# Will this change to a Trainium2 kernel pass its check?

The kernel runs 3 model parts in a row (pe, gru, lumina) on the 8 cores of one Trainium2 chip. It is written with Tile and Bass and kept as a source tree under src/, which a build step joins into one file. The check builds it, runs it in the instruction-level simulator with the race detector on, and compares the outputs with a reference. The source before the change passes.

## The change

~~~diff
--- a/src/pe/layer.py
+++ b/src/pe/layer.py
@@ -27,8 +27,8 @@
     loads = start(k)
     loads.x[TILES - 1].done(k.sp)
     up, down = load.up_weights(k), load.down_weights(k)
-    k.stream.each(load.output_weights(k), 4, 1)
-    k.stream.each(up[:6], 4, 2)
+    for key, out, in_ in (*load.output_weights(k), *up[:6]):
+        k.stream.push(key, out, in_)
     projected, s = first.run(k, loads)
     k.pe.after(k.act, projected.tables)
     k.cols = vectors.turn(k, loads.late, project.BANK_SPARE)
@@ -41,9 +41,8 @@
         k.pool.after(k.dve, projected.turns[2, 0].raw)
         k.sp.after(k.pool, k.pool.mark(nc.gpsimd.memset(sb.pe_xo[:, 1], 0.0)))
         load.own_rows(k, loads.own)
-        k.stream.each(lumina_load.mod_weights(k), 4, 1)
-        k.stream.each(up[6:], 4, 2)
-        k.stream.each(down[:4], 3, 1)
+        for key, out, in_ in (*lumina_load.mod_weights(k), *up[6:], *down[:2]):
+            k.stream.push(key, out, in_)
     projected.late[1] = load_behind_projections
     def after_maxes():
         own.append(output.Own(k, loads.own, s.narrow.read[s.narrow.count - 1]))
@@ -57,7 +56,7 @@
     own, read = own
     k.pe.after(k.dve, read)
     k.x.arrived(k.sp, "mix2")
-    k.stream.each(down[4:], 3, 1, [(k.pe, k.mod)])
+    k.stream.each(down[2:], 4, 1, [(k.pe, k.mod)])
     h2 = output.run(k, own.mark, lambda count: warm(k, banks.of("warm_wo"), count))
     tables.use(k, tables.GELU)
     mod.send(k, read, h2)
~~~

## Review

The change replaces five calls of k.stream.each by pushes and moves the split of the down weights. Where are stream, each and push defined and who calls them in src/?

~~~text
$ grep -rnE 'stream|def each|def push' src
src/main.py:6:from src.common.stream import Stream
src/main.py:18:        self.stream, self.x = Stream(tc, self.sp), Exchange(tc, nc)
src/pe/output.py:30:        k.stream.wait(k.pe, f"w_o{i}")
src/pe/layer.py:30:    k.stream.each(load.output_weights(k), 4, 1)
src/pe/layer.py:31:    k.stream.each(up[:6], 4, 2)
src/pe/layer.py:44:        k.stream.each(lumina_load.mod_weights(k), 4, 1)
src/pe/layer.py:45:        k.stream.each(up[6:], 4, 2)
src/pe/layer.py:46:        k.stream.each(down[:4], 3, 1)
src/pe/layer.py:60:    k.stream.each(down[4:], 3, 1, [(k.pe, k.mod)])
src/pe/mlp.py:15:            k.stream.wait(k.pe, f"w_up{j // 4}")
src/pe/mlp.py:38:                    k.stream.wait(k.pe, f"w_dn{j // 4}")
src/gru/output.py:18:            k.stream.wait(k.pe, f"g_w_o{i}")
src/gru/layer.py:9:            k.stream.push(key, out, in_, [(k.pe, mark), (k.dve, k.x2_moved)])
src/gru/state.py:49:    g.state[s] = k.dve.mark(nc.vector.stream_shuffle(sb.g_h[:, :], sb.g_hs[:, :], SWAP))
src/gru/steps.py:38:        k.stream.wait(k.pe, f"g_w_back{i}")
src/gru/steps.py:66:        k.stream.wait(k.pe, f"g_w_in{i}")
src/common/stream.py:5:        self.sems = [tc.alloc_semaphore(f"stream_{i}") for i in range(LANES)]
src/common/stream.py:8:    def push(self, key, out, in_, free=(), most=LANES):
src/common/stream.py:21:    def each(self, loads, most, chunks, free=()):
src/common/stream.py:31:        name = f"stream_{lane}"
src/lumina/output.py:13:        k.stream.wait(k.pe, f"l_w_o{i}")
src/lumina/layer.py:4:        k.stream.push(key, out, in_, [(k.pe, k.up_done[7])])
src/lumina/layer.py:7:        k.stream.pieces(key, pieces, [(k.pe, k.down_done)], 3)
src/lumina/mlp.py:11:        k.stream.wait(k.pe, key)
src/lumina/mlp.py:32:    k.stream.wait(k.pe, "l_down")
src/lumina/mod.py:21:        k.stream.wait(k.pe, f"l_mod{i}")
src/lumina/fold.py:13:            self.k.stream.wait(line, f"l_qkv{i}")
~~~

The grep showed Stream in src/common/stream.py, with push at line 8 and each at line 21. How do push, pieces, each and wait choose a lane, a semaphore and a count?

~~~text
$ cat -n src/common/stream.py | sed -n '1,60p'
1	LANES = 6
2	class Stream:
3	    def __init__(self, tc, sp):
4	        self.sp = sp
5	        self.sems = [tc.alloc_semaphore(f"stream_{i}") for i in range(LANES)]
6	        self.count = 0
7	        self.at = {}
8	    def push(self, key, out, in_, free=(), most=LANES):
9	        i, lane = self.count, self.count % LANES
10	        if i >= most:
11	            self.arrived(self.sp, i - most)
12	        for line, mark in free:
13	            self.sp.after(line, mark)
14	        self.sp.e.dma_start(out=out, in_=in_).then_inc(self.sems[lane], 16)
15	        self.at[key] = i
16	        self.count += 1
17	    def pieces(self, key, parts, free=(), most=LANES):
18	        for i, (out, in_) in enumerate(parts):
19	            self.push((key, i), out, in_, free, most)
20	        self.at[key] = self.count - 1, len(parts)
21	    def each(self, loads, most, chunks, free=()):
22	        for key, out, in_ in loads:
23	            parts = [(out[:, i : i + chunks], in_[:, i : i + chunks]) for i in range(0, out.shape[1], chunks)]
24	            self.pieces(key, parts, free, most)
25	    def wait(self, line, key):
26	        last, count = self.at[key] if isinstance(self.at[key], tuple) else (self.at[key], 1)
27	        for i in range(max(last - count + 1, last - LANES + 1), last + 1):
28	            self.arrived(line, i)
29	    def arrived(self, line, i):
30	        lane, value = i % LANES, 16 * (i // LANES + 1)
31	        name = f"stream_{lane}"
32	        if line.seen.get(name, 0) < value:
33	            line.e.wait_ge(self.sems[lane], value)
34	            line.seen[name] = value
~~~

The grep also showed the changed calls in src/pe/layer.py at lines 30, 31, 44 to 46 and 60. In what order do these calls and the waits around them stand?

~~~text
$ cat -n src/pe/layer.py | sed -n '1,80p'
1	from src.common import banks, consts, tables, vectors
2	from src.common.lines import Batch
3	from src.common.warm import warm
4	from src.gru import layer as gru_layer
5	from src.lumina import layer as lumina_layer
6	from src.lumina import load as lumina_load
7	from src.lumina import mod
8	from src.pe import attention, first, load, mlp, output, project
9	from src.pe.config import TILES
10	class Loads:
11	    def __init__(self, k):
12	        tc = k.tc
13	        self.early, self.late, self.consts, self.qkv = (Batch(tc, n) for n in ("early", "late", "consts", "qkv"))
14	        self.angles, self.own = Batch(tc, "angles"), Batch(tc, "own")
15	        self.x = [Batch(tc, f"x{t}") for t in range(TILES)]
16	def start(k):
17	    loads = Loads(k)
18	    load.x_and_weights(k, loads.x, loads.qkv)
19	    consts.load(k, loads.consts)
20	    tables.use(k, tables.GATES)
21	    vectors.load_early(k, loads.early)
22	    load.angles(k, loads.angles)
23	    vectors.load_late(k, loads.late)
24	    return loads
25	def run(k):
26	    nc, sb = k.nc, k.sb
27	    loads = start(k)
28	    loads.x[TILES - 1].done(k.sp)
29	    up, down = load.up_weights(k), load.down_weights(k)
30	    k.stream.each(load.output_weights(k), 4, 1)
31	    k.stream.each(up[:6], 4, 2)
32	    projected, s = first.run(k, loads)
33	    k.pe.after(k.act, projected.tables)
34	    k.cols = vectors.turn(k, loads.late, project.BANK_SPARE)
35	    silu = mod.condition(k, (k.pool, k.cols))
36	    own = []
37	    def load_behind_projections():
38	        k.sp.after(k.pe, projected.last)
39	        k.sp.after(k.pe, projected.turns[2, 0].turned)
40	        k.sp.after(k.dve, projected.turns[2, 0].raw)
41	        k.pool.after(k.dve, projected.turns[2, 0].raw)
42	        k.sp.after(k.pool, k.pool.mark(nc.gpsimd.memset(sb.pe_xo[:, 1], 0.0)))
43	        load.own_rows(k, loads.own)
44	        k.stream.each(lumina_load.mod_weights(k), 4, 1)
45	        k.stream.each(up[6:], 4, 2)
46	        k.stream.each(down[:4], 3, 1)
47	    projected.late[1] = load_behind_projections
48	    def after_maxes():
49	        own.append(output.Own(k, loads.own, s.narrow.read[s.narrow.count - 1]))
50	        def column(j):
51	            k.mod = mod.columns(k, silu, (j,))
52	        calls = [*(lambda j=j: column(j) for j in range(9)), lambda: own.append(mod.keep(k, k.mod))]
53	        for i, call in enumerate(own[0].calls()):
54	            calls.insert(2 * i, call)
55	        return calls
56	    attention.run(k, projected, s, after_maxes)
57	    own, read = own
58	    k.pe.after(k.dve, read)
59	    k.x.arrived(k.sp, "mix2")
60	    k.stream.each(down[4:], 3, 1, [(k.pe, k.mod)])
61	    h2 = output.run(k, own.mark, lambda count: warm(k, banks.of("warm_wo"), count))
62	    tables.use(k, tables.GELU)
63	    mod.send(k, read, h2)
64	    act, x2_mark = mlp.up(k, h2)
65	    tables.use(k, tables.GATES)
66	    for line in (k.act, k.dve):
67	        k.x.departed(line, k.x.sent)
68	    gru_layer.prefetch(k, lumina_load.projection_weights(k))
69	    lumina_layer.prefetch_early(k)
70	    k.gains = mod.gains(k)
71	    entry = gru_layer.Entry(k, gru_layer.small_loads(k, [(k.pe, k.wo_done)]))
72	    angles = lumina_layer.Angles(k)
73	    return mlp.down(k, act, x2_mark, entry.chunk), entry, angles
~~~

The reads showed one lane and one 16-count per load, push waiting for load i minus most, and down[2:4] moving behind the k.mod wait at line 60. Open hazards: reuse of bytes by loads now issued with less throttle, partial waits, DMA shapes of whole loads, lane counts, order on sp. The reads also showed that up, down and the output weights come from load in src/pe. Which tiles and source slices does src/pe/load.py give to each load?

~~~text
$ cat -n src/pe/load.py | sed -n '1,80p'
1	from concourse import bass
2	from src.pe.config import TILES
3	from src.pe.plan import DN_HEAD
4	def x_and_weights(k, tiles, weights):
5	    names = iter(enumerate(("pe_w_q", "pe_w_k", "pe_w_v")))
6	    for t in range(TILES):
7	        tiles[t].load(k.nc.sync, k.sb.pe_x[:, t], k.ins["pe_x"][t * 128 : (t + 1) * 128, :])
8	        if t in (1, 2, 3):
9	            i, name = next(names)
10	            weights.load(k.nc.sync, k.sb.w_qkv[:, i], k.ins[name][:, :].rearrange("(p k) n -> p k n", k=8))
11	def angles(k, batch):
12	    for i, name in enumerate(("pe_cos", "pe_sin")):
13	        batch.load(k.nc.sync, k.sb.pe_angn[:, i], k.ins[name][:, :].rearrange("(t p) d -> p t d", p=128))
14	def own_rows(k, batch):
15	    nc, sb = k.nc, k.sb
16	    x = k.ins["pe_x"][:, :].rearrange("(i c b) d -> c i b d", c=8, b=16)
17	    mine = x[bass.ds(k.pid, 1)]
18	    batch.load(nc.sync, sb.pe_xo[:, 0], mine[0:1, 0:8].squeeze(0))
19	    batch.load(nc.sync, sb.pe_xo[0:32, 1], mine[0:1, 8:10].squeeze(0))
20	def output_weights(k):
21	    src = k.ins["pe_w_o"][:, :].rearrange("(k p) n -> p k n", p=128)
22	    return [(f"w_o{i}", k.sb.w_o[:, 4 * i : 4 * i + 4], src[:, 4 * i : 4 * i + 4]) for i in range(2)]
23	def up_weights(k):
24	    src = k.ins["pe_w_up"][:, :].rearrange("(k p) (g n) -> p g k n", p=128, n=512)
25	    return [(f"w_up{g}", k.sb.w_up[:, g], src[:, g]) for g in range(8)]
26	def down_weights(k):
27	    src = k.ins["pe_w_down"][:, :].rearrange("(j p) n -> p j n", p=128)
28	    head = DN_HEAD // 4
29	    out = [(f"w_dn{g}", k.sb.w_dn[:, 4 * g : 4 * g + 4], src[:, 4 * g : 4 * g + 4]) for g in range(head)]
30	    for g in range(head, 8):
31	        at = 4 * g - DN_HEAD
32	        out.append((f"w_dn{g}", k.sb.w_dn_tail[:, at : at + 4], src[:, 4 * g : 4 * g + 4]))
33	    return out
~~~

The reads also showed that the mod weights come from lumina_load. Which tiles and keys does src/lumina/load.py give, and are they pairs of out and in_ of equal shape?

~~~text
$ cat -n src/lumina/load.py | sed -n '1,80p'
1	def rows(k, name):
2	    return k.ins[name][:, :].rearrange("(k p) n -> p k n", p=128)
3	def projection_weights(k):
4	    ins, sb = k.ins, k.sb
5	    q, key, v = rows(k, "lumina_w_q"), rows(k, "lumina_w_k"), rows(k, "lumina_w_v")
6	    parts = ((0, q[:, :, 0:128]), (128, key[:, :, 0:128]), (256, q[:, :, 128:192]), (320, key[:, :, 128:192]), (384, v))
7	    return [(f"l_qkv{i}", sb.l_w_qkv[:, :, at : at + src.shape[2]], src) for i, (at, src) in enumerate(parts)]
8	def output_weights(k):
9	    w, sb = k.ins["lumina_w_o"], k.sb
10	    return [("l_w_o0", sb.l_w_o[:, 0], w[0:128, :]), ("l_w_o1", sb.l_w_o[0:64, 1], w[128:192, :])]
11	def mod_weights(k):
12	    src = rows(k, "lumina_w_mod")
13	    return [(f"l_mod{i}", k.sb.l_w_mod[:, 4 * i : 4 * i + 4], src[:, 4 * i : 4 * i + 4]) for i in range(3)]
14	def mlp_weights(k):
15	    sb, out = k.sb, []
16	    for key, dst, name in (("l_gate", sb.l_w_gate, "lumina_w_gate"), ("l_up", sb.l_w_up, "lumina_w_up")):
17	        src = rows(k, name)
18	        out.append((key, [(dst[:, c], src[:, c]) for c in range(src.shape[1])]))
19	    src = rows(k, "lumina_w_down")
20	    out.append(("l_down", [(sb.l_w_down[:, c, at : at + 512], src[:, c, at : at + 512]) for c in range(src.shape[1]) for at in range(0, 1536, 512)]))
21	    return out
22	def angles(k, batch):
23	    for i, name in enumerate(("lumina_cos", "lumina_sin")):
24	        batch.load(k.nc.gpsimd, k.sb.l_angn[:, i], k.ins[name][:, :].rearrange("(t p) d -> p t d", p=128))
~~~

Both load files showed out and in_ slices of equal size for the loads of the change; w_dn_tail is indexed from 4 * g - DN_HEAD, its source from 4 * g. The bytes of w_o, w_up, w_dn and w_dn_tail are set in src/pe/plan.py. Which tiles share bytes with them, and over which phases does each live?

~~~text
$ cat -n src/pe/plan.py | sed -n '1,70p'
1	from src.common.names import BF, F32, P
2	W_QKV, W_O, W_UP, W_DN, A0 = 4096, 10240, 26624, 92160, 157696
3	X_TILES = W_DN + 45056
4	DN_HEAD = 16
5	ROWS = (
6	    ("w_qkv", W_QKV, (P, 3, 8, P), BF, "start", "qkv"),
7	    ("w_o", W_O, (P, 8, 1024), BF, "start", "wo"),
8	    ("w_up", W_UP, (P, 8, 8, 512), BF, "start", "up"),
9	    ("w_dn", W_DN, (P, DN_HEAD, 1024), BF, "start", "down"),
10	    ("w_dn_tail", W_DN + DN_HEAD * 2048, (P, 32 - DN_HEAD, 1024), BF, "up", "down"),
11	    ("pe_x", X_TILES, (P, 10, 1024), BF, "start", "qkv"),
12	    ("pe_hT", A0, (P, 8, 1280), BF, "start", "qkv"),
13	    ("pe_hn", W_DN + 32768, (P, 4, 1024), BF, "start", "qkv"),
14	    ("pe_qb", A0 + 20736, (P, 2, 2, 512), BF, "start", "qkv"),
15	    ("pe_t1", A0 + 26624, (P, 2, 512), BF, "start", "qkv"),
16	    ("pe_t2", W_DN + 40960, (P, 2, 512), BF, "start", "qkv"),
17	    ("pe_cvb", A0 + 28672, (P, P), F32, "start", "qkv"),
18	    ("pe_qa", A0 + 29184, (P, 2, 1280), BF, "start", "att"),
19	    ("pe_ka", A0 + 34304, (P, 2, 1280), BF, "start", "att"),
20	    ("pe_va", A0 + 39424, (P, 10, 256), BF, "start", "att"),
21	    ("pe_cosT", A0 + 44544, (P, 1280), BF, "start", "qkv"),
22	    ("pe_sinT", A0 + 47104, (P, 1280), BF, "start", "qkv"),
23	    ("pe_mixall", A0 + 49664, (P, 8, 160), BF, "start", "wo"),
24	    ("v_bqkv", A0 + 53504, (1, 3, P), BF, "start", "qkv"),
25	    ("pe_angn", A0 + 52224, (P, 2, 10, 32), BF, "start", "qkv"),
26	    ("pe_angx", W_DN + 43008, (P, 8, 2, 32, 2), BF, "start", "qkv"),
27	    ("pe_PT0", A0, (P, 10, 512), BF, "att", "att"),
28	    ("pe_PT1", A0 + 10240, (P, 10, 512), BF, "att", "att"),
29	    ("pe_m2", A0 + 20480, (P, 2, 4, 2), F32, "att", "att"),
30	    ("pe_m1", A0 + 20608, (P, 2, 4), BF, "att", "att"),
31	    ("pe_ln", A0 + 20672, (P, 512), F32, "att", "att"),
32	    ("pe_rl", A0 + 22720, (P, 512), F32, "att", "att"),
33	    ("pe_mix", A0 + 24768, (P, 8, 160), BF, "att", "wo"),
34	    ("pe_xo", A0 + 44544, (P, 2, 1024), BF, "att", "att"),
35	    ("pe_x2e", W_QKV, (P, 8, 160), F32, "att", "up"),
36	    ("pe_x2", A0, (P, 8, 160), F32, "up", "down"),
37	    ("pe_x2b", A0 + 5120, (P, 8, 160), BF, "wo", "wo"),
38	    ("pe_c", A0 + 7680, (P, 8, 128), F32, "wo", "wo"),
39	    ("pe_cb", A0 + 11776, (P, 8, 32), F32, "wo", "wo"),
40	    ("pe_sq", A0 + 12800, (P, 8, 160), BF, "wo", "wo"),
41	    ("pe_h2", A0 + 15360, (P, 8, 160), BF, "wo", "up"),
42	    ("pe_rstd", A0 + 17920, (P, 2, 160), F32, "wo", "wo"),
43	    ("pe_hid", A0 + 29184, (P, 32, 160), BF, "up", "down"),
44	    ("pe_y0", A0 + 19200, (P, 8, 160), BF, "down", "l_att"),
45	    ("pe_y0n", A0 + 21760, (P, 2, 1024), BF, "down", "l_qkv"),
46	)
~~~

The plan showed that w_up (26624 to 92160), w_dn head (92160 to 124928) and w_o (10240 to 26624) hold no other row of that plan. The users of w_up and w_dn stand in src/pe/mlp.py. Which waits precede the matmuls that read w_up, w_dn and w_dn_tail?

~~~text
$ cat -n src/pe/mlp.py | sed -n '1,70p'
1	from src.common import banks, vectors
2	from src.common.names import ACT, ALU, P
3	from src.pe.config import HIDDEN, KC, OWN
4	from src.pe.plan import DN_HEAD
5	HC = HIDDEN // P
6	BANKS, BANKS_DOWN, BANKS_ROWS = banks.of("up"), banks.of("down"), banks.of("rows0")
7	def up(k, ready):
8	    nc, sb = k.nc, k.sb
9	    act = {}
10	    for line, mark in ready:
11	        k.pe.after(line, mark)
12	    for j in range(HC):
13	        ps = sb.bank(BANKS[j % 8])[:, 0:OWN]
14	        if j % 4 == 0:
15	            k.stream.wait(k.pe, f"w_up{j // 4}")
16	        k.pe.after(k.act, act.get(j - 8))
17	        for c in range(KC):
18	            inst = nc.tensor.matmul(ps, lhsT=sb.w_up[:, j // 4, c, (j % 4) * P : (j % 4 + 1) * P], rhs=sb.pe_h2[:, c], start=(c == 0), stop=(c == KC - 1))
19	        k.act.after(k.pe, k.pe.mark(inst))
20	        act[j] = k.act.mark(nc.scalar.activation(out=sb.pe_hid[:, j], in_=ps, func=ACT.Gelu_apprx_tanh, bias=vectors.col(k, "pe_b_up", j), scale=1.0))
21	        if j % 4 == 3:
22	            k.up_done[j // 4] = k.pe.n
23	    bias = sb.v_bdls[:, :].unsqueeze(2).broadcast_to([P, KC, OWN])
24	    k.dve.after(*ready[-1])
25	    k.x2_moved = k.dve.mark(nc.vector.tensor_tensor(out=sb.pe_x2[:, :, :], in0=sb.pe_x2e[:, :, :], in1=bias, op=ALU.add))
26	    return act, k.x2_moved
27	def down(k, act, x2_mark, follow):
28	    nc, sb = k.nc, k.sb
29	    y = {}
30	    for m in range(KC):
31	        ps = sb.bank(BANKS_DOWN[m % 4])[:, 0:OWN]
32	        k.pe.after(k.act, act[24 + m % 4])
33	        k.pe.after(k.dve, y.get(m - 4))
34	        for j in range(HC):
35	            if m == 0:
36	                k.pe.after(k.act, act[j])
37	                if j % 4 == 0:
38	                    k.stream.wait(k.pe, f"w_dn{j // 4}")
39	            w = sb.w_dn[:, j] if j < DN_HEAD else sb.w_dn_tail[:, j - DN_HEAD]
40	            inst = nc.tensor.matmul(ps, lhsT=w[:, m * P : (m + 1) * P], rhs=sb.pe_hid[:, j], start=(j == 0), stop=(j == HC - 1))
41	        k.dve.after(k.pe, k.pe.mark(inst))
42	        k.dve.after(k.dve, x2_mark)
43	        y[m] = k.dve.mark(
44	            nc.vector.scalar_tensor_tensor(out=sb.pe_y0[:, m], in0=ps, scalar=vectors.col(k, "pe_ls_m", m), in1=sb.pe_x2[:, m], op0=ALU.mult, op1=ALU.add)
45	        )
46	        follow(m, y[m])
47	    k.down_done = k.pe.n
48	    return y
49	class RowsOf:
50	    def __init__(self, k, y):
51	        self.k, self.y = k, y
52	        self.a, self.b = k.sb.bank_bf(BANKS_ROWS[0]), k.sb.bank_bf(BANKS_ROWS[1])[0:32]
53	    def turn(self, chunks):
54	        k, sb = self.k, self.k.sb
55	        for m in chunks:
56	            k.pe.after(k.dve, self.y[m])
57	            k.nc.tensor.transpose(self.a[:, m * P : (m + 1) * P], sb.pe_y0[:, m, 0:P], sb.k_ident[:, :])
58	            inst = k.nc.tensor.transpose(self.b[:, m * P : (m + 1) * P], sb.pe_y0[:, m, P:OWN], sb.k_ident[:, :])
59	        self.turned = k.pe.mark(inst)
60	    def copy(self):
61	        k, sb = self.k, self.k.sb
62	        k.act.after(k.pe, self.turned)
63	        wide = k.act.mark(k.nc.scalar.copy(sb.pe_y0n[:, 0], self.a))
64	        return wide, k.act.mark(k.nc.scalar.copy(sb.pe_y0n[0:32, 1], self.b))
~~~

The mod weights are waited for in src/lumina/mod.py. Does each reader of l_w_mod stand behind a wait on its own key?

~~~text
$ cat -n src/lumina/mod.py | sed -n '1,60p'
1	from src.common import banks, vectors
2	from src.common.names import ACT, P
3	from src.lumina.config import GAIN_A, GAIN_M, KC, SHIFT_A
4	BANK = banks.of("mod")
5	def vector(k, which, c=0, count=1):
6	    at = KC * which + c
7	    return k.sb.l_mod[:, :, :].rearrange("p r j -> p (r j)")[:, at : at + count]
8	def condition(k, cols):
9	    nc, sb = k.nc, k.sb
10	    cond = vectors.col(k, "lumina_cond", 0, KC)
11	    k.act.after(*cols)
12	    k.pool.after(*cols)
13	    k.pool.after(k.act, k.act.mark(nc.scalar.activation(out=sb.l_th[:, :], in_=cond, func=ACT.Tanh, scale=0.5)))
14	    k.pool.chain(nc.gpsimd.tensor_mul(sb.l_c0[:, :], sb.l_th[:, :], cond))
15	    k.pool.chain(nc.gpsimd.tensor_add(sb.l_c0[:, :], sb.l_c0[:, :], cond))
16	    return k.pool.mark(nc.gpsimd.tensor_scalar_mul(sb.l_silu[:, :], sb.l_c0[:, :], 0.5))
17	def chunk(k, j, silu):
18	    nc, sb = k.nc, k.sb
19	    k.pe.after(k.pool, silu)
20	    for i in range(3):
21	        k.stream.wait(k.pe, f"l_mod{i}")
22	    for c in range(KC):
23	        inst = nc.tensor.matmul(sb.bank(BANK)[:, j : j + 1], lhsT=sb.l_w_mod[:, c, j * P : (j + 1) * P], rhs=sb.l_silu[:, c : c + 1], start=(c == 0), stop=(c == KC - 1))
24	    return inst
25	def columns(k, silu, blocks):
26	    for j in blocks:
27	        inst = chunk(k, j, silu)
28	    return k.pe.mark(inst)
29	def keep(k, mark):
30	    k.dve.after(k.pe, mark)
31	    return k.dve.mark(k.nc.vector.tensor_add(k.sb.l_modown[:, :], k.sb.bank(BANK)[:, 0:9], vectors.col(k, "lumina_b_mod", 0, 9)))
32	def send(k, read, past):
33	    for line, m in (*past, (k.dve, read)):
34	        k.pool.after(line, m)
35	    k.x.gather("mod", k.sb.l_mod[:, :, :], k.sb.l_modown[:, :])
36	def gains(k):
37	    nc, sb = k.nc, k.sb
38	    k.x.arrived(k.dve, "mod")
39	    nc.vector.tensor_copy(sb.l_sh[:, :], vector(k, SHIFT_A, 0, KC))
40	    nc.vector.tensor_scalar_add(sb.l_g1[:, :], vector(k, GAIN_A, 0, KC), 1.0)
41	    return k.dve.mark(nc.vector.tensor_scalar_add(sb.l_g2[:, :], vector(k, GAIN_M, 0, KC), 1.0))
~~~

The w_o wait is in src/pe/output.py at line 30. Which waits stand before each read of w_o?

~~~text
$ cat -n src/pe/output.py | sed -n '1,80p'
1	from src.common import banks, consts, norm, vectors
2	from src.common.names import ALU, P
3	from src.pe.config import EPS, KC, OWN, WIDTH
4	BANKS, BANK_B, BANKS_OWN, BANKS_NORM, BANKS_NORM_B = (banks.of(name) for name in ("wo", "wo_b", "own", "norm", "norm_b"))
5	A, B = slice(0, P), slice(P, OWN)
6	class Own:
7	    def __init__(self, k, batch, free):
8	        self.k = k
9	        batch.done(k.pe)
10	        k.pe.after(*free)
11	    def calls(self):
12	        return [lambda i=i: self.quarter(i) for i in range(4)]
13	    def quarter(self, i):
14	        k, nc, sb, half = self.k, self.k.nc, self.k.sb, i // 2
15	        ps = sb.bank_bf(BANKS_OWN[half])[:, 0 : 4 * OWN].rearrange("p (k t) -> p k t", k=4)
16	        for c in (2 * i, 2 * i + 1):
17	            nc.tensor.transpose(ps[:, c % 4, 0:P], sb.pe_xo[:, 0, c * P : (c + 1) * P], sb.k_ident[:, :])
18	            inst = nc.tensor.transpose(ps[:, c % 4, P:OWN], sb.pe_xo[:, 1, c * P : (c + 1) * P], sb.k_ident[:, 0:32])
19	        if i % 2:
20	            k.dve.after(k.pe, k.pe.mark(inst))
21	            k.dve.after(k.pool, k.cols)
22	            rows = slice(4 * half, 4 * half + 4)
23	            bias = sb.v_bols[:, rows].unsqueeze(2).broadcast_to([P, 4, OWN])
24	            self.mark = k.dve.mark(nc.vector.tensor_tensor(out=sb.pe_x2e[:, rows], in0=ps, in1=bias, op=ALU.add))
25	def first_tokens(k, x_mark):
26	    nc, sb = k.nc, k.sb
27	    for j in range(2):
28	        k.x.arrived(k.pe, f"mix{j}")
29	    for i in range(2):
30	        k.stream.wait(k.pe, f"w_o{i}")
31	    k.pe.after(k.dve, x_mark)
32	    k.dve.after(k.dve, x_mark)
33	    read, parts = {}, []
34	    for m in range(KC):
35	        ps = sb.bank(BANKS[m % 4])[:, 0:P]
36	        k.pe.after(k.dve, read.get(m - 4))
37	        for r in range(KC):
38	            inst = nc.tensor.matmul(ps, lhsT=sb.w_o[:, r, m * P : (m + 1) * P], rhs=sb.pe_mixall[:, r, A], start=(r == 0), stop=(r == KC - 1))
39	        k.dve.after(k.pe, k.pe.mark(inst))
40	        x = sb.pe_x2e[:, m, A]
41	        read[m] = k.dve.mark(nc.vector.scalar_tensor_tensor(out=x, in0=ps, scalar=vectors.col(k, "pe_ls_a", m), in1=x, op0=ALU.mult, op1=ALU.add))
42	        k.act.after(k.dve, read[m])
43	        parts.append((sb.pe_x2b[:, m, A], k.act, k.act.mark(nc.scalar.copy(sb.pe_x2b[:, m, A], x))))
44	    return read[KC - 1], parts
45	def last_tokens(k):
46	    nc, sb = k.nc, k.sb
47	    k.x.arrived(k.pe, "mix2")
48	    n = OWN - P
49	    ps = sb.bank(BANK_B)[:, 0 : KC * n].rearrange("p (m t) -> p m t", t=n)
50	    for m in range(KC):
51	        for r in range(KC):
52	            w = sb.w_o[:, r, m * P : (m + 1) * P]
53	            inst = nc.tensor.matmul(ps[:, m], lhsT=w, rhs=sb.pe_mixall[:, r, B], start=m + r == 0, stop=r == KC - 1, skip_group_check=True)
54	    k.wo_done = k.pe.mark(inst)
55	    k.dve.after(k.pe, k.wo_done)
56	    x, t, scale = sb.pe_x2e[:, :, B], sb.pe_cb[:, :, :], vectors.col(k, "pe_ls_a", 0, KC).unsqueeze(2).broadcast_to([P, KC, n])
57	    k.dve.chain(nc.vector.tensor_mul(t, ps, scale))
58	    mark = k.dve.mark(nc.vector.tensor_add(x, t, x))
59	    k.act.after(k.dve, mark)
60	    return mark, (k.act, k.act.mark(nc.scalar.copy(sb.pe_x2b[:, :, B], x)))
61	def run(k, x_mark, warm):
62	    sb, eps = k.sb, consts.eps(k, EPS)
63	    mark, parts = first_tokens(k, x_mark)
64	    (last_mark, rounded), ready = last_tokens(k), []
65	    first = norm.feature_norm(
66	        k, sb.pe_x2e[:, :, A], mark, parts, sb.pe_c[:, :, :], sb.pe_sq[:, :, A], sb.pe_rstd[:, 1, A], sb.pe_rstd[:, 0, A], KC, P, WIDTH,
67	        eps, BANKS_NORM, sb.pe_h2[:, :, A], lambda i: vectors.col(k, "pe_g_m", i), lambda i: vectors.col(k, "pe_b_m", i),
68	    )
69	    next(first)
70	    last = norm.short_norm(
71	        k, last_mark, sb.pe_x2e[:, :, B], sb.pe_x2b[:, :, B], rounded, sb.pe_cb[:, :, :], sb.pe_sq[:, :, B], sb.pe_rstd[:, 1, B], sb.pe_rstd[:, 0, B], KC, OWN - P,
72	        WIDTH, eps, BANKS_NORM_B, sb.pe_h2[:, :, B], vectors.col(k, "pe_g_m", 0, KC), vectors.col(k, "pe_b_m", 0, KC), lambda i, m: ready.append((k.dve, m)),
73	    )
74	    next(last)
75	    next(first)
76	    warm(3)
77	    next(last)
78	    warm(5)
79	    marks = norm.finish(first)
80	    norm.finish(last)
~~~

The reads showed that readers wait by key. Open: lane reuse at push 15, which waits 11. The rows of the other plans were not yet printed. Which rows of src/lumina place tiles, and where is l_w_mod?

~~~text
$ grep -rnE '^    \("|^[A-Z0-9_, ]+ = ' src/lumina
src/lumina/reduce.py:4:HALF = KC // 2
src/lumina/config.py:2:TOKENS, WIDTH, HIDDEN = 256, 1536, 4096
src/lumina/config.py:3:KC, XC = WIDTH // P, 6
src/lumina/config.py:4:HEADS = 3
src/lumina/config.py:5:TILES = TOKENS // P
src/lumina/config.py:6:OWN = 32
src/lumina/config.py:7:HC = HIDDEN // 8 // P
src/lumina/config.py:8:EPS = 1e-6
src/lumina/config.py:9:SCALE = 0.125
src/lumina/config.py:10:GRU_WIDTH = 768
src/lumina/config.py:11:SHIFT_A, GAIN_A, GATE_A, SHIFT_M, GAIN_M, GATE_M = range(6)
src/lumina/output.py:6:BANKS, BANKS_SUM, BANKS_NORM, BANK_SPARE = (banks.of(n) for n in ("part", "sum", "l_norm", "warm_wo2"))
src/lumina/mlp.py:6:BANKS_GATE, BANKS_UP, BANKS_DOWN, BANKS_SUM, BANKS_ROWS = (banks.of(n) for n in ("gate", "gated", "part2", "sum2", "rows2"))
src/lumina/project.py:4:BANKS, BANKS_MEAN, BANKS_V = banks.of("pack"), banks.of("mean"), banks.of("l_v")
src/lumina/plan.py:3:W0 = 68608
src/lumina/plan.py:4:V0 = 4096
src/lumina/plan.py:5:L0, L1 = A0, A0 + 29184 + 18048
src/lumina/plan.py:6:ROWS = (
src/lumina/plan.py:7:    ("l_w_qkv", W0, (P, 12, 576), BF, "down", "l_qkv"),
src/lumina/plan.py:8:    ("l_w_o", W0 + 13824, (P, 2, 1536), BF, "down", "l_wo"),
src/lumina/plan.py:9:    ("l_w_mod", W_DN + 32768, (P, 12, 1152), BF, "att", "wo"),
src/lumina/plan.py:10:    ("l_w_gate", W0 + 47616, (P, 12, 512), BF, "gru", "l_ff"),
src/lumina/plan.py:11:    ("l_w_up", W0 + 59904, (P, 12, 512), BF, "gru", "l_ff"),
src/lumina/plan.py:12:    ("l_w_down", W0 + 72192, (P, 4, 1536), BF, "gru", "l_down"),
src/lumina/plan.py:13:    ("l_silu", 3264, (P, 12), BF, "start", "wo"),
src/lumina/plan.py:14:    ("l_modown", 3296, (P, 9), F32, "start", "gru"),
src/lumina/plan.py:15:    ("l_mod", 3360, (P, 8, 9), F32, "start", "end"),
src/lumina/plan.py:16:    ("l_g1", 3648, (P, 12), F32, "start", "end"),
src/lumina/plan.py:17:    ("l_g2", 3712, (P, 12), F32, "start", "end"),
src/lumina/plan.py:18:    ("l_th", 3776, (P, 12), F32, "start", "gru"),
src/lumina/plan.py:19:    ("l_c0", 3872, (P, 12), F32, "start", "gru"),
src/lumina/plan.py:20:    ("l_nT", L0 + 1536, (P, 6, 32), BF, "l_in", "l_in"),
src/lumina/plan.py:21:    ("l_cx", L0 + 1920, (P, 6, 32), F32, "l_in", "l_in"),
src/lumina/plan.py:22:    ("l_sqx", L0 + 2688, (P, 6, 32), BF, "l_in", "l_in"),
src/lumina/plan.py:23:    ("l_rx", L0 + 3072, (P, 2, 32), F32, "l_in", "l_in"),
src/lumina/plan.py:24:    ("l_nall", L0 + 7680, (P, 8, 6, 32), BF, "up", "l_qkv"),
src/lumina/plan.py:25:    ("l_sh", 3936, (P, 12), BF, "start", "end"),
src/lumina/plan.py:26:    ("l_brow", W0 + 22272, (P, 576), BF, "gru", "l_qkv"),
src/lumina/plan.py:27:    ("l_f0", L0 + 5120, (P, 576), F32, "gru", "l_in"),
src/lumina/plan.py:28:    ("l_f1", L0 + 10752, (P, 576), F32, "gru", "l_in"),
(86 lines in all)
~~~

l_w_mod lies at W_DN + 32768, 12 times 1152 times 2 is 27648 bytes, over w_dn_tail; down[2:4] is w_dn head, so the tail still waits for k.mod. The attention run must emit the mod columns before line 60 for k.mod to mark them. Do all nine mod columns get emitted before attention.run in src/pe/attention.py returns?

~~~text
$ cat -n src/pe/attention.py | sed -n '86,145p'
86	    k.pe.after(k.pool, p.blank)
87	    k.pe.after(k.act, n.copied[TILES - 1])
88	    return State(k)
89	def run(k, p, s, after_maxes):
90	    for i in (1, 2):
91	        p.turns[i, 1].hold(k.pe)
92	    for which in range(2):
93	        k.pe.after(k.act, p.raw[2, which])
94	    k.pe.after(*s.early_ring.read[s.early_ring.count - 1])
95	    tables.use(k, tables.ATTENTION)
96	    maxes = s.maxes
97	    units = [unit for job in JOBS for unit in units_of(job)]
98	    later, last = {}, []
99	    for call in p.beside:
100	        maxes.pop(0)()
101	        call()
102	    k.pe.after(*s.wide_first.read[s.wide_first.count - 1])
103	    beside = len(maxes)
104	    for i in range(len(units) + 2 + LATER[-1]):
105	        if i < len(units):
106	            score(k, s, *units[i])
107	        if i in p.late:
108	            p.late[i]()
109	        while maxes and len(maxes) > beside - (i + 1) * beside / (len(units) - SPARE):
110	            maxes.pop(0)()
111	            if not maxes:
112	                last = after_maxes()
113	        if last:
114	            last.pop(0)()
115	        if 2 <= i < len(units) + 2:
116	            job, t, tiles = units[i - 2]
117	            k.pe.after(k.dve, p.values[2])
118	            value(k, s, job, t, tiles)
119	            if t + tiles == TILES:
120	                later[i + LATER[0]] = lambda job=job: invert(k, s, job)
121	                later[i + LATER[1]] = lambda job=job: divide(k, s, job)
122	        if i in later:
123	            later[i]()
124	    return s
~~~

attention.py showed the calls that after_maxes returns popped one per pass of the loop, and layer.py line 57 unpacks own, which after_maxes and the last of these calls fill, so k.mod is likely set by line 60; the sender of mix2 was not shown. No hazard opened by the change is seen to fire; ring depth stays unread. What does the check give?

## Verdict

1. The change sends w_o, w_up, l_mod and w_dn0-1 as one DMA each with six in flight, and moves w_dn2-3 behind mix2 and k.mod, with most 4.
2. Bytes: w_dn2-3 stay in the w_dn head, below W_DN + 32768. l_w_mod starts there and shares bytes with w_dn_tail, whose loads still wait for k.mod (layer.py 60); mod.py 20-28 puts that mark behind all l_mod waits and reads. Lines 38-40 of layer.py still guard the l_mod loads.
3. Reads: output.py 30, mod.py 21, mlp.py 15 and 38 wait by key; for these keys Stream.wait covers one load or four pieces, fewer than six lanes.
4. Counts, the weightiest risk: 2 + 6 + 3 + 2 + 2 = 15 pushes precede line 60. Push 14 waits for load 8; push 15 waits for 11, so sp skips direct waits for 9 and 10, whose lanes pushes 15 and 16 take. These are l_mod1 and l_mod2, and pe waited for both before k.mod, which push 15 awaits before its DMA. Pushes 17 to 20 reuse lanes of 11 to 14, awaited at 15 to 18.
5. Order: sp awaits mix2 before line 60 in both versions; the l_mod loads precede it, and pe first awaits w_dn2 in mlp.down. No new cycle is seen.
6. Open: DMA ring depth and the mix2 sender were not read; both likely harmless. The kernel likely passes.

Forecast: passes.

## The check

~~~text
tile_stack_pe_gru_lumina.py: 47 modules, 2155 lines
Relative error of output 0 in the simulator: 2.944e-03
Relative error of output 1 in the simulator: 4.073e-03
Relative error of output 2 in the simulator: 4.555e-03
1 passed
~~~

## What the pass rests on

The check passed on all 8 cores. The safety of the tail loads over l_w_mod rests on line 59's k.mod mark or on mix2 before it. Who sends mix2?

~~~text
$ grep -rnE 'mix\{|mix2|"mix|x\.(gather|send|arrived)|def (gather|arrived|departed)' src
src/pe/output.py:28:        k.x.arrived(k.pe, f"mix{j}")
src/pe/output.py:47:    k.x.arrived(k.pe, "mix2")
src/pe/layer.py:58:    k.x.arrived(k.sp, "mix2")
src/pe/attention.py:82:        k.x.scatter(f"mix{j}", sb.pe_mixall[:, :, own : own + each], sb.pe_mix[:, :, own : own + each])
src/schedule.py:38:        k.x.arrived(k.pool, "nall")
src/schedule.py:49:        k.x.arrived(k.pool, "att1")
src/schedule.py:55:        k.x.arrived(k.sp, "h2b")
src/common/stream.py:29:    def arrived(self, line, i):
src/common/results.py:11:        k.x.send(key, self.buf[:, at : at + n], src, repeat="R p f -> S R p f")
src/common/results.py:13:    def arrived(self, k, line):
src/common/results.py:15:            k.x.arrived(line, key)
src/common/exchange.py:14:    def gather(self, key, dst, src, behind=None):
src/common/exchange.py:18:    def arrived(self, line, key):
src/common/exchange.py:23:    def departed(self, line, sent):
src/lumina/reduce.py:21:    k.x.arrived(k.pe, f"{key}{half}")
src/lumina/output.py:34:    def gather(half, mark):
src/lumina/output.py:37:        k.x.gather(f"h2{'ab'[half]}", sb.l_h2all[:, :, chunks].rearrange("p r c t -> p r (c t)"), sb.l_h2[:, chunks].rearrange("p c t -> p (c t)"), (k.pool, "att1"))
src/lumina/mlp.py:16:            k.x.arrived(k.pe, ("h2a", "h2b")[c // 6])
src/lumina/project.py:57:    k.x.arrived(k.pe, "nall")
src/lumina/mod.py:35:    k.x.gather("mod", k.sb.l_mod[:, :, :], k.sb.l_modown[:, :])
src/lumina/mod.py:38:    k.x.arrived(k.dve, "mod")
src/lumina/enter.py:29:    k.x.gather("nall", sb.l_nall[:, :, :, :].rearrange("p r c t -> p r (c t)"), sb.l_nT[:, :, :].rearrange("p c t -> p (c t)"), (k.pool, "mod"))
~~~

The emission order of the mod columns and of the last attention units decides what mix2 implies. Which units, JOBS and LATER does src/pe/attention.py set before line 86?

~~~text
$ cat -n src/pe/attention.py | sed -n '1,80p'
1	from src.common import banks, softmax, tables
2	from src.common.names import AXIS, P
3	from src.pe.config import CHUNKS, SCALE, TILES
4	PIECES = ((0, 512), (512, 768))
5	BANKS_NARROW, BANKS_WIDE, BANKS_FIRST = banks.of("max")[:1], banks.of("max")[1:2], banks.of("max_first")[::2]
6	BANKS_SCORE, BANKS_OUT, BANKS_EARLY = banks.of("score"), banks.of("out"), banks.of("tile")
7	JOBS = [(j, h) for j in range(len(CHUNKS)) for h in range(2)]
8	SPARE = 9
9	EARLY = 2
10	LATER = (1, 3)
11	class State:
12	    def __init__(self, k):
13	        self.narrow, self.wide, self.wide_first = (softmax.Pass(slots) for slots in (BANKS_NARROW, BANKS_WIDE, BANKS_FIRST))
14	        self.score_ring, self.early_ring = softmax.Pass(BANKS_SCORE), softmax.Pass(BANKS_EARLY)
15	        self.rows, self.scored, self.weighed, self.inverse, self.divided = {}, {}, {}, {}, {}
16	        self.first, self.maxes, row = [], [], None
17	        for i, job in enumerate(JOBS):
18	            first, second, finish = max_units(k, self, job, i < EARLY)
19	            self.first += first if i < EARLY else []
20	            units = second if i < EARLY else [unit for pair in zip(first, second) for unit in pair]
21	            self.maxes += [units[0], *([row] if row else []), *units[1:]]
22	            row = finish
23	        self.maxes.append(row)
24	    def early(self, k, count):
25	        for _ in range(count):
26	            self.first.pop(0)()
27	def max_units(k, s, job, early):
28	    sb, nc = k.sb, k.nc
29	    j, h = job
30	    _, _, t0, n, _, _ = CHUNKS[j]
31	    tiles = n // P
32	    m, marks = sb.pe_m1[:, h, 0:tiles], []
33	    def unit(t, i):
34	        k0, width = PIECES[i]
35	        ring = ((s.early_ring if early else s.narrow), (s.wide if s.score_ring.count else s.wide_first))[i]
36	        softmax.max_unit(k, ring, sb.pe_qa[:, h, t0 + t * P : t0 + (t + 1) * P], sb.pe_ka[:, h], k0, width, sb.pe_m2[:, h, t, i : i + 1])
37	        if (t, i) == (tiles - 1, 1):
38	            k.dve.after(*ring.read[ring.count - 1])
39	            marks.append(k.dve.mark(nc.vector.reduce_max(out=m, in_=sb.pe_m2[:, h, 0:tiles], axis=AXIS.X)))
40	    def finish():
41	        copier = k.dve if s.score_ring.count else k.act
42	        s.rows[job] = copier, softmax.max_rows(k, m, marks[0], tiles, s.narrow, sb.pe_qa[64:65, h, t0 : t0 + n], copier)
43	    return [lambda t=t: unit(t, 0) for t in range(tiles)], [lambda t=t: unit(t, 1) for t in range(tiles)], finish
44	def units_of(job):
45	    tiles = 512 // CHUNKS[job[0]][3]
46	    return [(job, t, tiles) for t in range(0, TILES, tiles)]
47	def score(k, s, job, t, tiles):
48	    sb, (j, h) = k.sb, job
49	    _, _, t0, n, _, _ = CHUNKS[j]
50	    probs = (sb.pe_PT0, sb.pe_PT1)[h]
51	    if t == 0:
52	        k.pe.after(*s.rows[job])
53	    free = (k.pe, s.weighed.get((j - 1, h, t + tiles - 1)))
54	    keys = [sb.pe_ka[:, h, u * P : (u + 1) * P] for u in range(t, t + tiles)]
55	    s.scored[job, t] = softmax.score_unit(k, s.score_ring, sb.pe_qa[:, h, t0 : t0 + n], keys, n, SCALE, probs[:, t : t + tiles, 0:n], free)
56	def value(k, s, job, t, tiles):
57	    sb, (j, h) = k.sb, job
58	    n = CHUNKS[j][3]
59	    probs = (sb.pe_PT0, sb.pe_PT1)[h]
60	    if t == 0:
61	        k.pe.after(k.dve, s.divided.get((j - 1, h)))
62	    for u in range(t, t + tiles):
63	        s.weighed[j, h, u] = softmax.value_unit(k, sb.bank(BANKS_OUT[h])[:, 0:n], sb.pe_va[:, u, h * P : h * P + P], probs[:, u, 0:n], s.scored[job, t], u == 0, u == TILES - 1)
64	def invert(k, s, job):
65	    sb, (j, h) = k.sb, job
66	    n = CHUNKS[j][3]
67	    mine, sums = softmax.halves(h == 1)
68	    k.act.after(k.pe, s.weighed[j, h, TILES - 1])
69	    k.act.after(k.dve, s.divided.get((j - 1, h)))
70	    k.act.chain(softmax.log(k, sb.pe_ln[mine, 0:n], sb.bank(BANKS_OUT[h])[sums, 0:n]))
71	    s.inverse[job] = k.act.mark(softmax.inverse(k, sb.pe_rl[mine, 0:n], sb.pe_ln[mine, 0:n]))
72	def divide(k, s, job):
73	    sb, (j, h) = k.sb, job
74	    _, _, _, n, each, own = CHUNKS[j]
75	    mine = softmax.halves(h == 1)[0]
76	    src = sb.bank(BANKS_OUT[h])[mine, 0:n].rearrange("p (c w) -> p c w", w=each)
77	    rec = sb.pe_rl[mine, 0:n].rearrange("p (c w) -> p c w", w=each)
78	    k.dve.after(k.act, s.inverse[job])
79	    s.divided[job] = k.dve.mark(k.nc.vector.tensor_mul(sb.pe_mix[mine, :, own : own + each], src, rec))
80	    if h == 1:
~~~

attention.py line 82 scatters mix2, and its printed half stops at line 80, so its marks were not shown. The mark k.mod may be redundant if mix2 includes the core's own send. What do scatter and arrived in src/common/exchange.py wait for?

~~~text
$ cat -n src/common/exchange.py | sed -n '1,40p'
1	class Exchange:
2	    def __init__(self, tc, nc):
3	        self.tc, self.nc = tc, nc
4	        self.left, self.sent = tc.alloc_semaphore("exchange_left"), 0
5	        self.came = {}
6	    def send(self, key, dst, src, behind=None, **pattern):
7	        if behind:
8	            self.arrived(*behind)
9	        sem = self.tc.alloc_semaphore(f"came_{key}")
10	        self.nc.gpsimd.remote_dma_broadcast_einops(dst, src, sem, self.left, **pattern)
11	        self.sent += self.nc.gpsimd.remote_dma_broadcast_local_sem_inc
12	        self.came[key] = (sem, 16)
13	        return self.sent
14	    def gather(self, key, dst, src, behind=None):
15	        return self.send(key, dst, src, behind, repeat="R p f -> S p R f")
16	    def scatter(self, key, dst, src, behind=None):
17	        return self.send(key, dst, src, behind, rearrange="R p S f -> S p R f")
18	    def arrived(self, line, key):
19	        sem, value = self.came[key]
20	        if line.seen.get(key, 0) < value:
21	            line.e.wait_ge(sem, value)
22	            line.seen[key] = value
23	    def departed(self, line, sent):
24	        if line.seen.get("left", 0) < sent:
25	            line.e.wait_ge(self.left, sent)
26	            line.seen["left"] = sent
~~~

The scatter at the end of divide was cut off. Which lines wait before it, and is the pool held behind the dve mark of divide?

~~~text
$ cat -n src/pe/attention.py | sed -n '79,86p'
79	    s.divided[job] = k.dve.mark(k.nc.vector.tensor_mul(sb.pe_mix[mine, :, own : own + each], src, rec))
80	    if h == 1:
81	        k.pool.after(k.dve, s.divided[job])
82	        k.x.scatter(f"mix{j}", sb.pe_mixall[:, :, own : own + each], sb.pe_mix[:, :, own : own + each])
83	def begin(k, p, n):
84	    for which in range(2):
85	        p.turns[0, which].hold(k.pe)
86	    k.pe.after(k.pool, p.blank)
~~~

Which lines does the changed file now hold around the wait on mix2?

~~~text
$ cat -n src/pe/layer.py | sed -n '36,64p'
36	    own = []
37	    def load_behind_projections():
38	        k.sp.after(k.pe, projected.last)
39	        k.sp.after(k.pe, projected.turns[2, 0].turned)
40	        k.sp.after(k.dve, projected.turns[2, 0].raw)
41	        k.pool.after(k.dve, projected.turns[2, 0].raw)
42	        k.sp.after(k.pool, k.pool.mark(nc.gpsimd.memset(sb.pe_xo[:, 1], 0.0)))
43	        load.own_rows(k, loads.own)
44	        for key, out, in_ in (*lumina_load.mod_weights(k), *up[6:], *down[:2]):
45	            k.stream.push(key, out, in_)
46	    projected.late[1] = load_behind_projections
47	    def after_maxes():
48	        own.append(output.Own(k, loads.own, s.narrow.read[s.narrow.count - 1]))
49	        def column(j):
50	            k.mod = mod.columns(k, silu, (j,))
51	        calls = [*(lambda j=j: column(j) for j in range(9)), lambda: own.append(mod.keep(k, k.mod))]
52	        for i, call in enumerate(own[0].calls()):
53	            calls.insert(2 * i, call)
54	        return calls
55	    attention.run(k, projected, s, after_maxes)
56	    own, read = own
57	    k.pe.after(k.dve, read)
58	    k.x.arrived(k.sp, "mix2")
59	    k.stream.each(down[2:], 4, 1, [(k.pe, k.mod)])
60	    h2 = output.run(k, own.mark, lambda count: warm(k, banks.of("warm_wo"), count))
61	    tables.use(k, tables.GELU)
62	    mod.send(k, read, h2)
63	    act, x2_mark = mlp.up(k, h2)
64	    tables.use(k, tables.GATES)
~~~

The looks showed the k.stream.each of the down loads at line 59, behind mix2 at line 58 and the pe mark k.mod; dve runs mod.keep before the last divide, so mix2 alone likely covers the mod reads too when it counts the core's own send. Does the kernel fail once sp has neither of these two waits ahead of the down loads?

The order of the sp loads at line 59 behind the mod matmuls guards l_w_mod, which shares bytes with w_dn_tail from W_DN + 32768 on. It is carried by the k.mod mark and by mix2, likely each enough alone, so both go. sp then waits for stream loads only, and the w_dn4 loads can overwrite l_w_mod while pe has yet to read it in src/lumina/mod.py line 23. Likely the race detector reports a RaceCondition between the w_dn_tail load and that matmul.

~~~diff
--- a/src/pe/layer.py
+++ b/src/pe/layer.py
@@ -55,8 +55,7 @@
     attention.run(k, projected, s, after_maxes)
     own, read = own
     k.pe.after(k.dve, read)
-    k.x.arrived(k.sp, "mix2")
-    k.stream.each(down[2:], 4, 1, [(k.pe, k.mod)])
+    k.stream.each(down[2:], 4, 1)
     h2 = output.run(k, own.mark, lambda count: warm(k, banks.of("warm_wo"), count))
     tables.use(k, tables.GELU)
     mod.send(k, read, h2)
~~~

The run likely fails with a data race, RaceCondition, between a DMA of sp that writes w_dn_tail and a pe matmul or earlier load of l_w_mod in the same bytes; a SemaphoreRace on a stream lane is less likely.

~~~text
tile_stack_pe_gru_lumina.py: 47 modules, 2154 lines
E   concourse.bass_interp.WorkerRaceCondition: Worker process crashed during simulation: 1 (exit code 1), 2 (exit code 1), 3 (exit code 1), 4 (exit code 1), 5 (exit code 1), 6 (exit code 1), 7 (exit code 1), 8 (exit code 1)
E   Worker 1 raised bass_rust.RaceCondition: Single-core race (core 0)
E   READ(timed_kernel/l_w_mod_178) without proper synchronization with prior op WRITE(timed_kernel/w_dn_tail_121) that updates stream_5 to 64, but this READ only waited on stream_5 >= 16. The prior op is SDMA packets on HWDGE queue of SP (qSPDynamicHW) engines 0,1,2,3,4,5,6,7,8,9,10,11,12,13,14,15 (#55 on engine 0).
E   Prior Instruction I-1611 :  SP DMACopy wait:S[stream_1]>=64 out=[dt.bfloat16@timed_kernel/w_dn_tail_121_set:[[16384, 128], [1, 1024]]] in=[dt.bfloat16@pe_w_down_set+2097152:[[1024, 128], [1, 1024]]] queue=qSPDynamicHW mode=Copy oob_is_err=True cce_op=AluOpType.bypass single_packet=False ant_dge_precooked=True  update:S[stream_5]+=16 layer=timed_kernel
E   Current Instruction I-1372 :  PE Matmult wait:S[stream_4]>=32 out=[dt.float32@psum_banks_set:[[4096, 128], [1, 1]]] in=[dt.bfloat16@timed_kernel/l_silu_182_set:[[12, 128], [1, 1]], dt.bfloat16@timed_kernel/l_w_mod_178_set:[[13824, 128], [1, 128]]] start_tensor_calc=True stop_tensor_calc=False tile_size=(128, 128) tile_position=(0, 0)  layer=timed_kernel
E   Prior WRITE AP: PhysicalAccessPattern(ap=[[16384, 128], [1, 1024]], offset=0, dtype=dt.bfloat16, dynamic_ap_info=None, memref='timed_kernel/w_dn_tail_121', memsetref='timed_kernel/w_dn_tail_121_set', shape_register=None, bass_ap=None)
E   Current READ AP: PhysicalAccessPattern(ap=[[13824, 128], [1, 128]], offset=0, dtype=dt.bfloat16, dynamic_ap_info=None, memref='timed_kernel/l_w_mod_178', memsetref='timed_kernel/l_w_mod_178_set', shape_register=None, bass_ap=None)
E   Shadow view of prior WRITE:46
E   Shadow view of current READ:647
E   Prior Instruction Traceback:
E     File "test_sim_stack_pe_gru_lumina.py", line 1161, in test_tile_stack_pe_gru_lumina
E       _rtest()
E     File "test_sim_stack_pe_gru_lumina.py", line 867, in test_tile_stack_pe_gru_lumina
E       _ret = tile_stack_pe_gru_lumina_kernel(tc, ins, outs)
E     File "src/main.py:36, in tile_stack_pe_gru_lumina_kernel
E       schedule__run(k)
E     File "src/schedule.py:15, in schedule__run
E       schedule__stages(k)
E     File "src/schedule.py:21, in schedule__stages
E       y, entry, angles = pe_layer__run(k)
E     File "src/pe/layer.py:58, in pe_layer__run
E       k.stream.each(down[2:], 4, 1)
E     File "src/common/stream.py:24, in each
E       self.pieces(key, parts, free, most)
E     File "src/common/stream.py:19, in pieces
E       self.push((key, i), out, in_, free, most)
E     File "src/common/stream.py:14, in push
E       self.sp.e.dma_start(out=out, in_=in_).then_inc(self.sems[lane], 16)
E   Current Instruction Traceback:
E     File "test_sim_stack_pe_gru_lumina.py", line 1161, in test_tile_stack_pe_gru_lumina
E       _rtest()
E     File "test_sim_stack_pe_gru_lumina.py", line 867, in test_tile_stack_pe_gru_lumina
E       _ret = tile_stack_pe_gru_lumina_kernel(tc, ins, outs)
E     File "src/main.py:36, in tile_stack_pe_gru_lumina_kernel
E       schedule__run(k)
E     File "src/schedule.py:15, in schedule__run
E       schedule__stages(k)
E     File "src/schedule.py:21, in schedule__stages
E       y, entry, angles = pe_layer__run(k)
E     File "src/pe/layer.py:55, in pe_layer__run
...
E     File "src/lumina/mod.py:23, in lumina_mod__chunk
E       inst = nc.tensor.matmul(sb.bank(lumina_mod__BANK)[:, j : j + 1], lhsT=sb.l_w_mod[:, c, j * common_names__P : (j + 1) * common_names__P], rhs=sb.l_silu[:, c : c + 1], start=(c == 0), stop=(c == lumina_config__KC - 1))
E   caused by RuntimeError: in instruction I-1372: OpDebugInfo(OpDebugInfoData { op_name: None, tensorizer_id: None, filename: Some("tile_stack_pe_gru_lumina.py"), lineno: Some(1186), bass_funcname: Some("lumina_mod__chunk"), kernel_name: Some("test_tile_stack_pe_gru_lumina:timed_kernel"), 
E   (The other workers' errors are in this exception's `raised`, and on stderr.)
1 failed
~~~

## Why

In src/pe/layer.py the change moves w_dn2 and w_dn3 behind sp's wait on mix2 and the k.mod mark; these two loads lie in w_dn, below W_DN + 32768. From there l_w_mod and w_dn_tail share bytes, and in the version that passed the w_dn_tail loads keep both waits. With both removed, the run ended in a RaceCondition: the pe matmul at src/lumina/mod.py line 23 read l_w_mod unordered with an sp load of w_dn_tail that updates stream_5. The waits went together, so the runs do not isolate which one suffices; nor do they isolate the lane reuse after whole loads. Loads of w_dn_tail over l_w_mod held where sp first waited for mix2 and k.mod, and failed with neither.

Read before the verdict: src/common/stream.py:1-60, src/pe/layer.py:1-80, src/pe/load.py:1-80, src/lumina/load.py:1-80, src/pe/plan.py:1-70, src/pe/mlp.py:1-70, src/lumina/mod.py:1-60, src/pe/output.py:1-80, src/pe/attention.py:86-145.
